# Will this change to a Trainium2 kernel pass its check?

The kernel runs 3 model parts in a row (whispd, granmoe, helium) on the 8 cores of one Trainium2 chip. It is written with Tile and Bass and kept as a source tree under src/, which a build step joins into one file. The check builds it, runs it in the instruction-level simulator with the race detector on, and compares the outputs with a reference. The source before the change passes.

## The change

~~~diff
--- a/src/common/stream.py
+++ b/src/common/stream.py
@@ -1,7 +1,7 @@
 RING = 8
 class Load:
-    def __init__(self, name, dst, src, after=(), ahead=RING):
-        self.name, self.dst, self.src, self.after, self.ahead = name, dst, src, after, ahead
+    def __init__(self, name, dst, src, after=()):
+        self.name, self.dst, self.src, self.after, self.ahead, self.gap = name, dst, src, after, RING, 0
 def slot(k, i):
     return k.sem(f"stream.{i % RING}")
 def complete(k, engine, i):
@@ -14,6 +14,8 @@
             if before >= 0:
                 complete(k, k.sp, before)
         k.sp.dma_start(out=load.dst, in_=load.src).then_inc(slot(k, i), 16)
+        for _ in range(load.gap):
+            k.sp.nop()
 def need(k, engine, index, name):
     complete(k, engine, index[name])
 
--- a/src/granmoe/experts.py
+++ b/src/granmoe/experts.py
@@ -55,11 +55,11 @@
     hidden(k, 0)
     for e in range(1, EXPERTS):
         products(k, e, ORDERS[e][:4], index)
-        if e < 3:
-            fold.matrix(k, e + 1, 0, index)
-        turned(k, e - 1)
-        if e < 3:
-            fold.matrix(k, e + 1, 1, index)
+        for m in (0, 1):
+            if m == 1:
+                turned(k, e - 1)
+            if e == 1:
+                fold.matrix(k, 3, m, index)
         products(k, e, ORDERS[e][4:], index)
         hidden(k, e)
         down(k, e - 1, index)
--- a/src/pace.py
+++ b/src/pace.py
@@ -1,17 +1,11 @@
 STEPS = (
-    ("wco.0", 5, ()),
-    ("wco.3", 3, ()),
-    ("wup.0", 8, (("kv.vals", 6),)),
-    ("wu0.4", 3, ()),
-    ("wd0.2", 8, (("cross.mix_t", 1),)),
-    ("wu1.4", 3, ()),
-    ("wd1.2", 8, (("mlp.part", 2),)),
-    ("wg2.0", 8, (("hand.act", 1), ("hand.dve", 1))),
+    ("wco.0", 5, 3),
+    ("wg0.0", 5, 8),
+    ("k_cache.0", 8, 0),
 )
 def set(loads):
-    steps, ahead = {name: (n, after) for name, n, after in STEPS}, loads[0].ahead
+    steps, (ahead, gap) = {name: (n, gap) for name, n, gap in STEPS}, (loads[0].ahead, 0)
     for load in loads:
-        ahead, after = steps.pop(load.name, (ahead, ()))
-        load.ahead, load.after = ahead, (*after, *load.after)
+        load.ahead, load.gap = ahead, gap = steps.pop(load.name, (ahead, gap))
     assert not steps, steps
 
--- a/src/schedule.py
+++ b/src/schedule.py
@@ -117,8 +117,9 @@
     tables.logs(k)
     mlp.down(k, index)
     handover.scatter(k)
+    fold.expert(k, 1, index)
     handover.emit(k)
-    fold.expert(k, 1, index)
+    fold.expert(k, 2, index)
 def granmoe(k, index):
     cache.zeros(k)
     exchange.blank_elsewhere(k, k.t.y0_rest, k.t.y1, k.t.y2)
~~~

## Review

The change moves the fold calls in src/schedule.py around lines 117 to 124. What is the order of calls in lines 1 to 80 of the schedule, and where are the loads built and paced?

~~~text
$ cat -n src/schedule.py | sed -n '1,80p'
1	from src import pace
2	from src.common import consts, exchange, stream, tables, vectors, warm
3	from src.common.order import wait
4	from src.granmoe import combine, experts, fold
5	from src.granmoe import loads as granmoe_loads
6	from src.granmoe import tokens as granmoe_tokens
7	from src.helium import attend, cache, output
8	from src.helium import loads as helium_loads
9	from src.helium import qkv as helium_qkv
10	from src.helium import tokens as helium_tokens
11	from src.whispd import biases, cross_attn, cross_kv, cross_q, handover, loads, mlp, norms, out_proj, qkv, self_attn
12	NORM = 28
13	def emit(k):
14	    every = loads.weights(k) + granmoe_loads.weights(k) + helium_loads.caches(k) + helium_loads.weights(k)
15	    pace.set(every)
16	    index = {load.name: i for i, load in enumerate(every)}
17	    enter(k, every)
18	    whispd(k, index)
19	    granmoe(k, index)
20	    helium(k, index)
21	    settle(k)
22	def enter(k, every):
23	    stream.issue(k, every, 0, 1)
24	    vectors.fetch(k, k.sp, "gain", loads.group(k, "gain"))
25	    stream.issue(k, every, 1)
26	    tables.logs(k)
27	    k.locate()
28	    vectors.fetch(k, k.pool, "keys", loads.group(k, "keys"))
29	    consts.emit(k)
30	    consts.below_keys(k, 0, 3)
31	    vectors.fetch(k, k.pool, "values", loads.group(k, "values"))
32	    vectors.fetch(k, k.pool, "out", loads.below_x(k))
33	    exchange.meet(k)
34	    for name in ("cross", "mlp"):
35	        vectors.fetch(k, k.pool, name, loads.group(k, name))
36	    vectors.fetch(k, k.pool, "granmoe", granmoe_loads.vectors(k))
37	    vectors.fetch(k, k.pool, "helium", helium_loads.vectors(k))
38	def whispd(k, index):
39	    self_attention(k, index)
40	    cross_attention(k, index)
41	    feed_forward(k, index)
42	def self_attention(k, index):
43	    t = k.t
44	    wait(k, k.pe, ("consts.pool", 1), ("consts.dve", 2))
45	    warm.spin(k, 30, bank=3)
46	    norms.statistics(k, index)
47	    norms.normalize(k)
48	    cross_kv.turned(k, 0, index)
49	    cross_kv.lifted(k, 0)
50	    norms.first_gains(k)
51	    qkv.seed(k)
52	    biases.keys(k)
53	    norms.turn_in(k)
54	    cross_kv.product_keys(k, 0, index)
55	    cross_kv.keys_copied(k, 0)
56	    consts.below_keys(k, 3, 8)
57	    cross_kv.product_values(k, 0, index)
58	    cross_kv.values_copied(k, 0)
59	    qkv.queries(k, index)
60	    qkv.keys(k, index)
61	    cross_kv.turned(k, 1, index)
62	    cross_kv.lifted(k, 1)
63	    self_attn.scores(k)
64	    self_attn.maxima(k)
65	    consts.below_keys(k, 8, 12)
66	    qkv.values(k, index)
67	    self_attn.rows(k)
68	    biases.values(k)
69	    self_attn.shift(k)
70	    self_attn.mix(k)
71	    cross_kv.product_keys(k, 1, index)
72	    self_attn.turned(k)
73	    cross_kv.keys_copied(k, 1)
74	    out_proj.gather(k, "heads", t.mix_t, t.mix_all, ("self.dve", 7))
75	    source_tiles(k, index)
76	    out_proj.project(k, "heads", index, "wo", t.mix_all)
77	def source_tiles(k, index):
78	    for i in range(1, 6):
79	        if i < 5:
80	            cross_kv.turned(k, i + 1, index)
~~~

The change rewrites the loop over experts in src/granmoe/experts.py. Which tiles, banks and semaphores do products, hidden, turned and down use there?

~~~text
$ cat -n src/granmoe/experts.py | sed -n '1,80p'
1	from src.common import exchange
2	from src.common.kinds import FN, MUL
3	from src.common.matmul import chain
4	from src.common.order import wait
5	from src.common.stream import need
6	from src.common.transpose import turn
7	from src.granmoe import fold, tokens
8	from src.granmoe.config import EXPERTS
9	from src.granmoe.loads import block
10	ORDERS = (tokens.ORDER, *((2, 3, 4, 5, 0, 1),) * (EXPERTS - 1))
11	def products(k, e, slots, index):
12	    t, ring, order = k.t, e % 2, ORDERS[e]
13	    seen = {(w, block(slot)) for w in ("wg", "wu") for slot in order[: order.index(slots[0])]}
14	    for slot in slots:
15	        if e == 0:
16	            wait(k, k.pe, ("mlp.act", 2), ("mlp.part", 2))
17	            tokens.ready(k, k.pe, slot)
18	        if slot == 0:
19	            wait(k, k.pe, ("moe.fd", 4 * e + 4))
20	        for w, bank, done, used in (("wg", 4, "moe.g", "moe.silu"), ("wu", 6, "moe.u", "moe.hid")):
21	            if slot == order[0] and e >= 2:
22	                wait(k, k.pe, (used, e - 1))
23	            if (w, block(slot)) not in seen:
24	                need(k, k.pe, index, f"{w}{e}.{block(slot)}")
25	                seen.add((w, block(slot)))
26	            last = k.pe.matmul(k.ps[bank + ring][:, :], lhsT=t.h_m[:, slot, :], rhs=getattr(t, f"{w}{e}")[:, slot, :], start=slot == order[0], stop=slot == order[-1], skip_group_check=True)
27	            if slot == order[-1]:
28	                last.then_inc(k.sem(done), 1)
29	def hidden(k, e):
30	    t, ring = k.t, e % 2
31	    wait(k, k.act, ("moe.g", e + 1), ("moe.hid", max(e - 1, 0)), ("moe.rs", 2))
32	    k.act.activation(out=t.silu[:, ring, :], in_=k.ps[4 + ring][:, :], func=FN.Silu, scale=t.moe_rstd[:, 0:1]).then_inc(k.sem("moe.silu"), 1)
33	    wait(k, k.dve, ("moe.u", e + 1), ("moe.silu", e + 1), ("moe.t", max(e - 1, 0)), ("moe.gated", 1))
34	    k.dve.scalar_tensor_tensor(out=t.hidden[:, ring, :], in0=k.ps[6 + ring][:, :], scalar=t.gated[:, e : e + 1], in1=t.silu[:, ring, :], op0=MUL, op1=MUL).then_inc(k.sem("moe.hid"), 1)
35	def turned(k, e):
36	    t, ring = k.t, e % 2
37	    wait(k, k.pe, ("moe.hid", e + 1), ("moe.hid_t", max(e - 1, 0)))
38	    turn(k.pe, [(k.pb[2 + ring][:, 128 * c : 128 * c + 128], t.hidden[:, ring, c:512:4]) for c in range(4)], t.ident).then_inc(k.sem("moe.t"), 1)
39	    wait(k, k.dve, ("moe.t", e + 1))
40	    if e == 0:
41	        exchange.left(k, k.dve, *((name, exchange.WITHIN) for name in ("slices", "heads", "heads2")))
42	    k.dve.tensor_copy(out=t.hidden_t[:, ring], in_=k.pb[2 + ring][:, 0:512].rearrange("f (c t) -> f c t", c=4)).then_inc(k.sem("moe.hid_t"), 1)
43	def down(k, e, index):
44	    t = k.t
45	    wait(k, k.pe, ("moe.hid_t", e + 1))
46	    for n in (0, 1):
47	        for c in range(4):
48	            if n == 0:
49	                need(k, k.pe, index, f"wd{e}.{c}")
50	            last = chain(k.pe, k.ps[n][:, :], [(t.hidden_t[:, e % 2, c, :], getattr(t, f"wd{e}")[:, c, 512 * n : 512 * n + 512])], opens=e == 0 and c == 0)
51	        if e == EXPERTS - 1:
52	            last.then_inc(k.sem("moe.y"), 1)
53	def emit(k, index):
54	    products(k, 0, ORDERS[0], index)
55	    hidden(k, 0)
56	    for e in range(1, EXPERTS):
57	        products(k, e, ORDERS[e][:4], index)
58	        if e < 3:
59	            fold.matrix(k, e + 1, 0, index)
60	        turned(k, e - 1)
61	        if e < 3:
62	            fold.matrix(k, e + 1, 1, index)
63	        products(k, e, ORDERS[e][4:], index)
64	        hidden(k, e)
65	        down(k, e - 1, index)
66	    turned(k, EXPERTS - 1)
67	    down(k, EXPERTS - 1, index)
~~~

The change drops the after conditions in src/pace.py and the ahead argument of Load. Where in src/ are Load, after, ahead, pace and fold used?

~~~text
$ grep -rnE 'Load\(|ahead|after|pace|fold|complete\(' src
src/pace.py:12:    steps, ahead = {name: (n, after) for name, n, after in STEPS}, loads[0].ahead
src/pace.py:14:        ahead, after = steps.pop(load.name, (ahead, ()))
src/pace.py:15:        load.ahead, load.after = ahead, (*after, *load.after)
src/schedule.py:1:from src import pace
src/schedule.py:4:from src.granmoe import combine, experts, fold
src/schedule.py:15:    pace.set(every)
src/schedule.py:107:    fold.expert(k, 0, index)
src/schedule.py:108:    consts.emit_folds(k)
src/schedule.py:121:    fold.expert(k, 1, index)
src/common/arena.py:2:from types import SimpleNamespace
src/common/arena.py:21:    t = SimpleNamespace()
src/common/stream.py:3:    def __init__(self, name, dst, src, after=(), ahead=RING):
src/common/stream.py:4:        self.name, self.dst, self.src, self.after, self.ahead = name, dst, src, after, ahead
src/common/stream.py:7:def complete(k, engine, i):
src/common/stream.py:11:        for name, count in load.after:
src/common/stream.py:13:        for before in sorted({i - load.ahead, i - RING}):
src/common/stream.py:15:                complete(k, k.sp, before)
src/common/stream.py:18:    complete(k, engine, index[name])
src/common/consts.py:29:def emit_folds(k):
src/common/consts.py:32:        for out, rows, n in ((t.fold24, 96, 24), (t.fold16, 128, 16), (t.fold3, 24, 3)):
src/common/plan.py:10:    ("fold24", [96, 24], BF16),
src/common/plan.py:11:    ("fold16", [128, 16], BF16),
src/common/plan.py:12:    ("fold3", [24, 3], BF16),
src/common/context.py:1:from types import SimpleNamespace
src/common/context.py:17:        self.at = SimpleNamespace(
src/whispd/handover.py:27:        chain(k.pe, k.ps[2 + bank][0:OWN, 0 : hi - lo], [(t.fold24[:], t.slices[:, lo:hi])], opens=True).then_inc(k.sem("hand.pe"), 1)
src/whispd/out_proj.py:18:def gather(k, name, src, out, after):
src/whispd/out_proj.py:19:    wait(k, k.pool, after)
src/whispd/loads.py:24:    return [Load(f"{dst}.{i}", w[:, n * i : n * i + n, :], src[:, n * i : n * i + n, :]) for i in range(pieces)]
src/whispd/loads.py:27:    mem = [Load(f"mem.{a}", k.t.mem[:, a:b, :], mem[:, a:b, :]) for a, b in ((0, 1), (1, 3), (3, 6))]
src/whispd/loads.py:29:    down = [Load(f"wdown.{m}", k.t.wdown[:, m, :], down[:, m, :]) for m in range(6)]
src/whispd/loads.py:31:        Load("x", k.t.x[0:96], k.ins["whispd_x"].rearrange("(p r) d -> r p d", p=2)),
src/granmoe/experts.py:7:from src.granmoe import fold, tokens
src/granmoe/experts.py:59:            fold.matrix(k, e + 1, 0, index)
src/granmoe/experts.py:62:            fold.matrix(k, e + 1, 1, index)
src/granmoe/loads.py:16:                out += [Load(f"{short}{e}.{s + c}", dst[:, s + c : s + c + 2, :], rows[:, c : c + 2, :]) for c in range(0, n, 2)]
src/granmoe/loads.py:18:        out += [Load(f"wd{e}.{c}", dst[:, c, :], rows[:, c, :]) for c in range(4)]
src/granmoe/combine.py:20:        chain(k.pe, k.ps[n][0:3, :], [(t.fold3[:], t.x2_in[:, 512 * n : 512 * n + 512])], opens=True).then_inc(k.sem("x2.pe"), 1)
src/granmoe/combine.py:35:        chain(k.pe, k.ps[n][0:16, :], [(t.fold16[:], t.y1_in[:, 512 * n : 512 * n + 512])], opens=True).then_inc(k.sem("y1.pe"), 1)
src/helium/loads.py:15:        out += [Load(f"{name}_cache.{n}", dst[:, 8 * n : 8 * n + 8, :], src[:, 8 * n : 8 * n + 8, :], READ_OUT) for n in range(3)]
(43 lines in all)
~~~

The grep showed that pace.set puts the pace conditions in front of those already in load.after and that src/helium/loads.py line 15 passes READ_OUT as the fourth field; the pace conditions were the guards of wup.0, wd0.2, wd1.2 and wg2.0. Where does src/common/plan.py place the tiles that these loads fill?

~~~text
$ cat -n src/common/plan.py | sed -n '1,80p'
1	from src.common.arena import lay
2	from src.common.kinds import BF16
3	PLACES, END = lay("consts", 0, [
4	    ("ident", [128, 128], BF16),
5	    ("seat", [97, 96], BF16),
6	    ("ones", [1, 192], BF16),
7	    ("quarter", [1, 96], BF16),
8	    ("mask", [96, 288], BF16),
9	    ("mask_t", [96, 3, 96], BF16),
10	    ("fold24", [96, 24], BF16),
11	    ("fold16", [128, 16], BF16),
12	    ("fold3", [24, 3], BF16),
13	    ("batch", [64, 24], BF16),
14	    ("ones_col", [128, 1], BF16),
15	])
~~~

The lines of src/common/plan.py place the constants alone and not the weight tiles, so the question of placement stays open. Which files in src/ call lay, and which names do they lay at which offsets?

~~~text
$ grep -rnE 'lay\(|PLACES|END\b' src
src/main.py:17:        k = Context(tc, ins, psum, shared.PLACES + whispd_plan.PLACES + granmoe_plan.PLACES + helium_plan.PLACES)
src/common/arena.py:5:FIRST, END = 16512, 229344
src/common/arena.py:11:assert FIRST + _at <= END, FIRST + _at
src/common/arena.py:12:def lay(region, start, rows):
src/common/arena.py:33:        nc.sbuf_tensor("slab", [128, END - FIRST], mybir.dt.uint8),
src/common/plan.py:3:PLACES, END = lay("consts", 0, [
src/whispd/plan.py:4:STREAM, _ = lay("stream", 0, [
src/whispd/plan.py:17:CONSTS, CONSTS_END = lay("consts", shared.END, [
src/whispd/plan.py:24:STATE, STATE_END = lay("state", 0, [
src/whispd/plan.py:52:OVER_X, _ = lay("state", AT["x"], [("probs_c", [128, 3, 12, 96], BF16)])
src/whispd/plan.py:53:OVER_PROBS, _ = lay("state", AT["x"], [("quarter_x", [96, 768], F32)])
src/whispd/plan.py:54:OVER_KEYS, _ = lay("state", AT["keys_c"], [
src/whispd/plan.py:58:OWN, OVER_END = lay("state", AT["keys_c"] + 7680, [("own", [24, 768], BF16)])
src/whispd/plan.py:60:assert OVER_END <= AT["values_c"]
src/whispd/plan.py:61:OVER_MEM, _ = lay("state", AT["mem_t"] + 1536, [("y0_rest", [64, 768], BF16)])
src/whispd/plan.py:62:PLACES = STREAM + CONSTS + STATE + OWN + OVER_MEM + OVER_X + OVER_PROBS + OVER_KEYS
src/granmoe/plan.py:4:EXPERTS, _ = lay("experts", 0, [(f"{n}{e}", [128, 4, 1024] if n == "wd" else [128, 8, 512], BF16) for e in range(4) for n in ("wg", "wu", "wd")])
src/granmoe/plan.py:5:CONSTS, CONSTS_END = lay("consts", before.CONSTS_END, [
src/granmoe/plan.py:14:LOW, LOW_END = lay("state", 0, [
src/granmoe/plan.py:21:assert LOW_END <= before.AT["keys_c"]
src/granmoe/plan.py:22:HIGH, HIGH_END = lay("state", before.AT["keys_c"], [
src/granmoe/plan.py:27:assert HIGH_END <= before.AT["keys_c"] + 7680
src/granmoe/plan.py:28:FAR, FAR_END = lay("state", before.AT["values_c"], [
src/granmoe/plan.py:33:assert FAR_END <= before.AT["mem_t"] + 1536
src/granmoe/plan.py:34:FOLD, _ = lay("state", before.STATE_END, [("repeat", [128, 2, 512], BF16)])
src/granmoe/plan.py:35:PLACES = EXPERTS + CONSTS + LOW + HIGH + FAR + FOLD
src/helium/plan.py:5:STREAM, _ = lay("stream", 0, [
src/helium/plan.py:22:CONSTS, _ = lay("consts", before.CONSTS_END, [
src/helium/plan.py:31:LOW, LOW_END = lay("state", before.LOW_END, [
src/helium/plan.py:47:assert LOW_END <= whispd.AT["keys_c"]
src/helium/plan.py:48:PLACES = STREAM + CONSTS + LOW
~~~

Region stream is laid at offset 0 both by src/whispd/plan.py line 4 and by src/helium/plan.py line 5, and experts is a region of its own. Which whispd tiles lie in stream, at which offsets?

~~~text
$ cat -n src/whispd/plan.py | sed -n '1,62p'
1	from src.common import plan as shared
2	from src.common.arena import lay
3	from src.common.kinds import BF16, F32
4	STREAM, _ = lay("stream", 0, [
5	    ("wq", [128, 6, 192], BF16),
6	    ("wk", [128, 6, 192], BF16),
7	    ("wv", [128, 6, 192], BF16),
8	    ("mem", [128, 6, 768], BF16),
9	    ("wck", [128, 6, 192], BF16),
10	    ("wcv", [128, 6, 192], BF16),
11	    ("wo", [128, 6, 768], BF16),
12	    ("wcq", [128, 6, 192], BF16),
13	    ("wco", [128, 6, 768], BF16),
14	    ("wup", [128, 6, 768], BF16),
15	    ("wdown", [128, 6, 768], BF16),
16	])
17	CONSTS, CONSTS_END = lay("consts", shared.END, [
18	    ("rows", [1, 3456], BF16),
19	    ("gains_in", [128, 36], BF16),
20	    ("gains", [128, 36], F32),
21	    ("k_bias", [128, 2, 3], F32),
22	    ("v_bias", [128, 2, 192], BF16),
23	])
24	STATE, STATE_END = lay("state", 0, [
25	    ("x", [97, 2, 768], BF16),
26	    ("xn", [96, 2, 768], BF16),
27	    ("h_t", [128, 6, 192], BF16),
28	    ("ln_stats", [96, 2, 2, 6], F32),
29	    ("ln_mean", [96, 2, 2], F32),
30	    ("ln_rstd", [96, 2], F32),
31	    ("ln_shift", [96, 1], F32),
32	    ("neg", [96, 3], BF16),
33	    ("neg9", [96, 9], F32),
34	    ("inverse", [96, 3], F32),
35	    ("queries", [128, 3, 96], BF16),
36	    ("keys", [128, 3, 192], BF16),
37	    ("values", [96, 2, 3, 65], BF16),
38	    ("probs", [96, 2, 288], BF16),
39	    ("mixed", [96, 192], BF16),
40	    ("mix_t", [32, 576], BF16),
41	    ("mix_all", [128, 6, 96], BF16),
42	    ("queries_c", [128, 3, 96], BF16),
43	    ("keys_c", [128, 12, 3, 128], BF16),
44	    ("values_c", [128, 12, 208], BF16),
45	    ("mem_t", [128, 2, 6, 128], BF16),
46	    ("mix_t2", [32, 576], BF16),
47	    ("mix_all2", [128, 6, 96], BF16),
48	    ("slices", [96, 768], BF16),
49	    ("y0", [128, 768], BF16),
50	])
51	AT = {name: at for name, _, _, _, at in STATE}
52	OVER_X, _ = lay("state", AT["x"], [("probs_c", [128, 3, 12, 96], BF16)])
53	OVER_PROBS, _ = lay("state", AT["x"], [("quarter_x", [96, 768], F32)])
54	OVER_KEYS, _ = lay("state", AT["keys_c"], [
55	    ("hid_t", [128, 6, 96], BF16),
56	    ("part", [96, 768], BF16),
57	])
58	OWN, OVER_END = lay("state", AT["keys_c"] + 7680, [("own", [24, 768], BF16)])
59	AT |= {name: at for name, _, _, _, at in OVER_KEYS}
60	assert OVER_END <= AT["values_c"]
61	OVER_MEM, _ = lay("state", AT["mem_t"] + 1536, [("y0_rest", [64, 768], BF16)])
62	PLACES = STREAM + CONSTS + STATE + OWN + OVER_MEM + OVER_X + OVER_PROBS + OVER_KEYS
~~~

The stream region has two plans laid over each other. Which helium tiles lie in it, at which offsets?

~~~text
$ cat -n src/helium/plan.py | sed -n '1,50p'
1	from src.common.arena import lay
2	from src.common.kinds import BF16, F32
3	from src.granmoe import plan as before
4	from src.whispd import plan as whispd
5	STREAM, _ = lay("stream", 0, [
6	    ("wq_h", [128, 16, 256], BF16),
7	    ("wk_h", [128, 16, 128], BF16),
8	    ("wv_h", [128, 16, 128], BF16),
9	    ("k_cache", [128, 24, 128], BF16),
10	    ("v_cache", [128, 24, 128], BF16),
11	    ("woh", [128, 16, 256], BF16),
12	    ("keys_t", [128, 24, 130], BF16),
13	    ("q_sparse", [128, 1560], BF16),
14	    ("x2_in", [24, 1024], BF16),
15	    ("x2", [24, 1024], BF16),
16	    ("mix_ht", [128, 2, 24], BF16),
17	    ("mix_hall", [128, 16, 24], BF16),
18	    ("y_t", [128, 2, 24], BF16),
19	    ("y_own", [24, 256], BF16),
20	    ("y2", [24, 8, 256], BF16),
21	])
22	CONSTS, _ = lay("consts", before.CONSTS_END, [
23	    ("hel_gain_in", [128, 16], BF16),
24	    ("hel_gain", [128, 16], F32),
25	    ("cos_in", [128, 1], BF16),
26	    ("sin_in", [128, 1], BF16),
27	    ("turn_by", [128, 4], F32),
28	    ("turned_cos", [128, 128], BF16),
29	    ("turn_all", [128, 128], BF16),
30	])
31	LOW, LOW_END = lay("state", before.LOW_END, [
32	    ("h_h", [128, 16, 24], BF16),
33	    ("squares", [128, 192], BF16),
34	    ("hel_rstd", [128, 24], F32),
35	    ("qk_t", [128, 72], BF16),
36	    ("v_t", [128, 24], BF16),
37	    ("v_new", [24, 128], BF16),
38	    ("hel_max", [64, 1], F32),
39	    ("hel_sum", [64, 1], F32),
40	    ("weights", [64, 129], F32),
41	    ("shares", [64, 129], BF16),
42	    ("shares_t", [128, 24, 2], BF16),
43	    ("newest", [64, 24], BF16),
44	    ("newest_t", [24, 24, 2], BF16),
45	    ("ones_all", [128, 128], BF16),
46	])
47	assert LOW_END <= whispd.AT["keys_c"]
48	PLACES = STREAM + CONSTS + LOW
~~~

READ_OUT is the after field of the cache loads. What does it hold, and in which order do the helium loads stand?

~~~text
$ cat -n src/helium/loads.py | sed -n '1,50p'
1	from src.common.stream import Load
2	READ_OUT = (("kv.pv", 6),)
3	READ_OUT2 = (("cq.pe", 1), ("heads2.pe", 2))
4	def vectors(k):
5	    t = k.t
6	    rows = [(t.hel_gain_in[:].rearrange("p (h c) -> p h c", h=2), k.ins["helium_g_a"].rearrange("(h p c) -> p h c", h=2, c=8))]
7	    for out, name in ((t.cos_in, "cos"), (t.sin_in, "sin")):
8	        src = k.ins["helium_" + name].rearrange("o i -> i o")
9	        rows += [(out[odd:128:2, :], src) for odd in (0, 1)]
10	    return rows
11	def caches(k):
12	    out = []
13	    for name in ("k", "v"):
14	        src, dst = k.ins[f"helium_{name}_past"].rearrange("b o s e -> s (b o) e"), getattr(k.t, name + "_cache")
15	        out += [Load(f"{name}_cache.{n}", dst[:, 8 * n : 8 * n + 8, :], src[:, 8 * n : 8 * n + 8, :], READ_OUT) for n in range(3)]
16	    return out
17	def weights(k):
18	    t, out = k.t, []
19	    for name, pieces in (("q", 4), ("k", 2), ("v", 2)):
20	        src = k.ins["helium_w_" + name].rearrange("(h p c) n -> p h c n", h=2, c=8)
21	        dst = getattr(t, f"w{name}_h")[:].rearrange("p (h c) n -> p h c n", h=2)
22	        n = 16 // pieces
23	        for i in range(pieces):
24	            h, c = divmod(n * i, 8)
25	            out.append(Load(f"w{name}_h.{i}", dst[:, h, c : c + n, :], src[:, h, c : c + n, :], READ_OUT))
26	    after, src = (*READ_OUT2, ("x2", 16)), k.ins["helium_w_o"].rearrange("(j p) n -> p j n", p=128)
27	    out += [Load(f"woh.{i}", t.woh[:, 4 * i : 4 * i + 4, :], src[:, 4 * i : 4 * i + 4, :], after) for i in range(4)]
28	    return out
~~~

The change calls fold.expert and fold.matrix, whose definitions no printed line has shown. What do the lines of src/granmoe/fold.py hold?

~~~text
$ grep -rnE . src/granmoe/fold.py
1:from src.common.kinds import ADD, FN, MUL
2:from src.common.order import wait
3:from src.common.stream import need
4:from src.granmoe.loads import block
5:REPEAT = 6
6:def matrix(k, e, m, index):
7:    t, w = k.t, ("wg", "wu")[m]
8:    rows = getattr(t, f"{w}{e}")
9:    need(k, k.act, index, f"{w}{e}.{block(REPEAT)}")
10:    need(k, k.dve, index, f"{w}{e}.{block(0)}")
11:    for c in (0, 1):
12:        n = 4 * e + 2 * m + c
13:        gain = lambda slot: t.moe_gain[:, slot : slot + 1]
14:        wait(k, k.act, ("moe.fd", max(n - 1, 0)), ("moe.gain", 1))
15:        k.act.activation(out=t.repeat[:, n % 2, :], in_=rows[:, REPEAT + c, :], func=FN.Copy, scale=gain(REPEAT + c)).then_inc(k.sem("moe.fa"), 1)
16:        wait(k, k.dve, ("moe.fa", n + 1), ("moe.gain", 1))
17:        k.dve.scalar_tensor_tensor(out=rows[:, c, :], in0=rows[:, c, :], scalar=gain(c), in1=t.repeat[:, n % 2, :], op0=MUL, op1=ADD).then_inc(k.sem("moe.fd"), 1)
18:def expert(k, e, index):
19:    for m in (0, 1):
20:        matrix(k, e, m, index)
~~~

matrix in src/granmoe/fold.py numbers its halves n from 8 to 11 for expert 2 and 12 to 15 for expert 3, so moe.fd keeps its sequence. wo lies at 20736 to 29952 and k_cache at 16384 to 22528 in region stream, both sharing bytes; k_cache waits on kv.pv. Who increments kv.pv, and where does it stand on its engine?

~~~text
$ grep -rnE . src/whispd/cross_kv.py
1:from src.common import exchange
2:from src.common.matmul import chain
3:from src.common.order import wait
4:from src.common.stream import need
5:from src.common.transpose import turn
6:from src.whispd import biases
7:from src.whispd.config import E, HEADS, WIDE
8:from src.whispd.qkv import pair_and_third
9:OWN = 6
10:PIECES = ((0, 4), (4, 6))
11:KEYS = (6, 0, 6, 5, 6, 5)
12:VALUES = (0, 2, 3, 2, 3, 2)
13:def values(t, i):
14:    return t.values_c[:, i, 0 : HEADS * WIDE].rearrange("p (h e) -> p h e", h=HEADS)
15:def turned(k, i, index):
16:    t = k.t
17:    need(k, k.pe, index, f"mem.{(0, 1, 1, 3, 3, 3)[i]}")
18:    wait(k, k.pe, ("kv.mem_t", i))
19:    turn(k.pe, [(k.pb[7][:, c * 128 : c * 128 + 128], t.mem[:, i, c:768:6]) for c in range(6)], t.ident).then_inc(k.sem("kv.turned"), 1)
20:def lifted(k, i):
21:    t = k.t
22:    wait(k, k.act, ("kv.turned", i + 1), ("kv.pv", max(i - 1, 0)))
23:    k.act.copy(out=t.mem_t[:, i % 2], in_=k.pb[7][:, 0:768].rearrange("p (c r) -> p c r", c=6)).then_inc(k.sem("kv.mem_t"), 1)
24:def product_keys(k, i, index):
25:    t, ps, mem_t = k.t, k.ps[KEYS[i]], k.t.mem_t[:, i % 2]
26:    if i == 0:
27:        need(k, k.pe, index, "wck.0")
28:        wait(k, k.pe, ("bias.dve", 2))
29:    wait(k, k.pe, ("kv.keys", max(2 * i - 2, 0)), ("kv.mem_t", i + 1))
30:    for n, (out, cols) in enumerate(pair_and_third(ps, 128)):
31:        last = chain(k.pe, out, [(t.wck[:, c, cols], mem_t[:, c, :]) for c in range(6)], opens=n == 0)
32:    last.then_inc(k.sem("kv.pk"), 1)
33:def product_values(k, i, index):
34:    t, mem_t = k.t, k.t.mem_t[:, i % 2]
35:    if i == 0:
36:        need(k, k.pe, index, "wcv.0")
37:    wait(k, k.pe, ("kv.vals", max(i - 1, 0)), ("kv.mem_t", i + 1))
38:    chain(k.pe, k.ps[VALUES[i]][:, 0:192], [(mem_t[:, c, :], t.wcv[:, c, :]) for c in range(6)], opens=True).then_inc(k.sem("kv.pv"), 1)
39:def keys_copied(k, i):
40:    wait(k, k.dve, ("kv.pk", i + 1), ("bias.dve", 2))
(53 lines in all)
~~~

The reader of wo is requested by src/schedule.py line 76, after source_tiles. Which engine reads wo in out_proj.project, and what does it wait on and increment?

~~~text
$ cat -n src/whispd/out_proj.py | sed -n '1,60p'
1	from src.common import exchange
2	from src.common.kinds import ds
3	from src.common.matmul import chain, row
4	from src.common.order import wait
5	from src.common.stream import need
6	from src.whispd.config import B_CO, ROWS
7	HALVES = ((0, 0, 512), (1, 512, 768))
8	def seed_x(k, index):
9	    need(k, k.pe, index, "x")
10	    wait(k, k.pe, ("vec.out", 32), ("consts.pool", 4), ("bias.dve", 3), ("kv.keys", 4))
11	    x = k.t.x[:].rearrange("q p d -> q (p d)")
12	    for bank, lo, hi in HALVES:
13	        chain(k.pe, k.ps[bank][0:ROWS, 0 : hi - lo], [(k.t.seat[:], x[:, ds(k.at.pe_half + lo, hi - lo)])], opens=True)
14	def seed_bias(k):
15	    wait(k, k.pe, ("vec.mlp", 80), ("ln_c.dve", 5), ("ln_c.act", 3))
16	    for bank, lo, hi in HALVES:
17	        row(k.pe, k.ps[bank][0:ROWS, 0 : hi - lo], k.t.ones[0:1, 0:96], k.t.rows[0:1, B_CO + lo : B_CO + hi])
18	def gather(k, name, src, out, after):
19	    wait(k, k.pool, after)
20	    exchange.within_half(k, name, lambda g, member: (out[32 * g : 32 * g + 32].rearrange("p j q -> p (j q)"), src[:]))
21	def project(k, name, index, weights, mixed):
22	    w = getattr(k.t, weights)
23	    for i in range(6):
24	        need(k, k.pe, index, f"{weights}.{i}")
25	    exchange.landed(k, k.pe, name, exchange.WITHIN)
26	    for bank, lo, hi in HALVES:
27	        chain(k.pe, k.ps[bank][0:ROWS, 0 : hi - lo], [(mixed[:, j, :], w[:, j, lo:hi]) for j in range(6)]).then_inc(k.sem(name + ".pe"), 1)
28	def residual(k, name):
29	    return [(k.ps[bank][0:ROWS, 0 : hi - lo], lo, [(name + ".pe", bank + 1)]) for bank, lo, hi in HALVES]
~~~

Line 38 of src/whispd/cross_kv.py increments kv.pv on the PE engine, and src/whispd/out_proj.py line 27 reads wo there later. Which other waits or transfers are put on k.sp in src/?

~~~text
$ grep -rnE '\.sp\b|nc\.sync|kv\.pv' src
src/main.py:21:        nc.sync.dma_start(out=y2[:, :], in_=k.t.y2[:].rearrange("b r c -> b (r c)"))
src/main.py:23:        nc.sync.dma_start(out=y1[:, :], in_=k.t.y1[:])
src/schedule.py:24:    vectors.fetch(k, k.sp, "gain", loads.group(k, "gain"))
src/common/stream.py:12:            k.sp.wait_ge(k.sem(name), count)
src/common/stream.py:15:                complete(k, k.sp, before)
src/common/stream.py:16:        k.sp.dma_start(out=load.dst, in_=load.src).then_inc(slot(k, i), 16)
src/common/context.py:7:        self.pe, self.act, self.dve, self.pool, self.sp = nc.tensor, nc.scalar, nc.vector, nc.gpsimd, nc.sync
src/whispd/cross_kv.py:22:    wait(k, k.act, ("kv.turned", i + 1), ("kv.pv", max(i - 1, 0)))
src/whispd/cross_kv.py:38:    chain(k.pe, k.ps[VALUES[i]][:, 0:192], [(mem_t[:, c, :], t.wcv[:, c, :]) for c in range(6)], opens=True).then_inc(k.sem("kv.pv"), 1)
src/whispd/cross_kv.py:43:    wait(k, k.act, ("kv.pv", i + 1))
src/helium/loads.py:2:READ_OUT = (("kv.pv", 6),)
~~~

No SP line in src/ other than those of the stream adds a compute wait, so once the change drops the pace waits, k_cache and v_cache follow kv.pv alone. Does the check report a race on the bytes of wo?

## Verdict

1. The change drops the pace waits on kv.vals, cross.mix_t, mlp.part, hand.act and hand.dve, adds SP nops, and moves the folds of experts 1, 2 and 3.
2. Folds: the order of n stays 0 to 15 and both halves of expert 3 precede its products; fold.py lines 14 and 16 guard repeat, experts.py line 19 guards the products. The early wg2 and wu2 loads now wait on transfers alone, so no cycle was found.
3. Counts: each load still waits for load i-8 on its slot (stream.py line 13), so the slot counts stay in sequence.
4. Memory in region stream: wo starts at 6912+9216+2304+2304=20736 and ends at 29952. k_cache starts at 8192+4096+4096=16384 and ends at 22528; v_cache ends at 28672. k_cache.2 (20480 to 22528) and the v_cache loads overwrite wo.
5. READ_OUT is kv.pv 6, incremented by PE in source_tiles (schedule.py line 75). PE reads wo later, in out_proj.project (line 76), after heads has landed.
6. Before, SP waited at wd0.2 for cross.mix_t 1, ahead of the caches. Now SP has no wait that covers that read; nops and transfer time give no order.
7. The placement of x2_in and the tiles written by cache.py was not followed and stays open. The heaviest risk is wo against the cache loads: it should fire as a data race.

Forecast: data race.

## The check

~~~text
tile_stack_whispd_granmoe_helium.py: 47 modules, 1657 lines
E   concourse.bass_interp.WorkerRaceCondition: Worker process crashed during simulation: 5 (exit code 1), 7 (exit code 1), 8 (exit code 1)
E   Worker 5 raised bass_rust.RaceCondition: Single-core race (core 4)
E   READ(timed_kernel/wo_111) without proper synchronization with prior op WRITE(timed_kernel/k_cache_186) that updates stream.4 to 176, but this READ only waited on stream.4 >= 32. The prior op is SDMA packets on HWDGE queue of SP (qSPDynamicHW) engines 0,1,2,3,4,5,6,7,8,9,10,11,12,13,14,15 (#86 on engine 0).
E   Prior Instruction I-891 :  SP DMACopy wait:S[stream.4]>=160 out=[dt.bfloat16@timed_kernel/k_cache_186_set+2048:[[3072, 128], [128, 8], [1, 128]]] in=[dt.bfloat16@helium_k_past_set+262144:[[128, 128], [16384, 8], [1, 128]]] queue=qSPDynamicHW mode=Copy oob_is_err=True cce_op=AluOpType.bypass single_packet=False ant_dge_precooked=True  update:S[stream.4]+=16 layer=timed_kernel
E   Current Instruction I-7122 :  PE Matmult wait:S[heads]>=32 out=[dt.float32@banks_set:[[4096, 96], [1, 512]]] in=[dt.bfloat16@timed_kernel/wo_111_set:[[4608, 128], [1, 512]], dt.bfloat16@timed_kernel/mix_all_137_set:[[576, 128], [1, 96]]] start_tensor_calc=False stop_tensor_calc=False tile_size=(128, 128) tile_position=(0, 0)  layer=timed_kernel
E   Prior WRITE AP: PhysicalAccessPattern(ap=[[3072, 128], [128, 8], [1, 128]], offset=2048, dtype=dt.bfloat16, dynamic_ap_info=None, memref='timed_kernel/k_cache_186', memsetref='timed_kernel/k_cache_186_set', shape_register=None, bass_ap=None)
E   Current READ AP: PhysicalAccessPattern(ap=[[4608, 128], [1, 512]], offset=0, dtype=dt.bfloat16, dynamic_ap_info=None, memref='timed_kernel/wo_111', memsetref='timed_kernel/wo_111_set', shape_register=None, bass_ap=None)
E   Shadow view of prior WRITE:504
E   Shadow view of current READ:523
E   Prior Instruction Traceback:
E     File "test_sim_stack_whispd_granmoe_helium.py", line 1161, in test_tile_stack_whispd_granmoe_helium
E       _rtest()
E     File "test_sim_stack_whispd_granmoe_helium.py", line 867, in test_tile_stack_whispd_granmoe_helium
E       _ret = tile_stack_whispd_granmoe_helium_kernel(tc, ins, outs)
E     File "src/main.py:19, in tile_stack_whispd_granmoe_helium_kernel
E       schedule__emit(k)
E     File "src/schedule.py:17, in schedule__emit
E       schedule__enter(k, every)
E     File "src/schedule.py:25, in schedule__enter
E       common_stream__issue(k, every, 1)
E     File "src/common/stream.py:16, in common_stream__issue
E       k.sp.dma_start(out=load.dst, in_=load.src).then_inc(common_stream__slot(k, i), 16)
E   Current Instruction Traceback:
E     File "test_sim_stack_whispd_granmoe_helium.py", line 1161, in test_tile_stack_whispd_granmoe_helium
E       _rtest()
E     File "test_sim_stack_whispd_granmoe_helium.py", line 867, in test_tile_stack_whispd_granmoe_helium
E       _ret = tile_stack_whispd_granmoe_helium_kernel(tc, ins, outs)
E     File "src/main.py:19, in tile_stack_whispd_granmoe_helium_kernel
E       schedule__emit(k)
E     File "src/schedule.py:18, in schedule__emit
E       schedule__whispd(k, index)
E     File "src/schedule.py:39, in schedule__whispd
E       schedule__self_attention(k, index)
E     File "src/schedule.py:76, in schedule__self_attention
E       whispd_out_proj__project(k, "heads", index, "wo", t.mix_all)
E     File "src/whispd/out_proj.py:27, in whispd_out_proj__project
E       common_matmul__chain(k.pe, k.ps[bank][0:whispd_config__ROWS, 0 : hi - lo], [(mixed[:, j, :], w[:, j, lo:hi]) for j in range(6)]).then_inc(k.sem(name + ".pe"), 1)
E     File "src/common/matmul.py:4, in common_matmul__chain
E       last = pe.matmul(out, lhsT=lhs_t, rhs=rhs, start=opens and i == 0, stop=i == len(pairs) - 1, skip_group_check=True)
E   caused by RuntimeError: in instruction I-7122: OpDebugInfo(OpDebugInfoData { op_name: None, tensorizer_id: None, filename: Some("tile_stack_whispd_granmoe_helium.py"), lineno: Some(245), bass_funcname: Some("common_matmul__chain"), kernel_name: Some("test_tile_stack_whispd_granmoe_helium:timed_kernel"), 
E   (The other workers' errors are in this exception's `raised`, and on stderr.)
1 failed
~~~

## Finding the cause

The check reports a data race: PE reads wo in the heads product while k_cache.2, load slot stream.4, writes the same bytes. Which tiles does src/helium/cache.py write in region stream, and what do those writes wait on?

~~~text
$ grep -rnE . src/helium/cache.py
1:from src.common.kinds import ADD, FREE, MUL
2:from src.common.order import wait
3:from src.common.stream import need
4:from src.common.transpose import turn
5:from src.helium.config import E
6:GROUP = 8
7:def zeros(k):
8:    wait(k, k.pool, ("mlp.down", 2))
9:    for i, (tensor, value) in enumerate(((k.t.q_sparse, 0.0), (k.t.ones_all, 1.0))):
10:        wait(k, k.pool, ("cache.zero", i))
11:        k.pool.memset(tensor[:], value).then_inc(k.sem("cache.zero"), 1)
12:def rotation(k):
13:    t, dve, d = k.t, k.dve, k.sem("rot.dve")
14:    even, odd = slice(0, 127, 2), slice(1, 128, 2)
15:    wait(k, dve, ("vec.helium", 80))
16:    dve.tensor_copy(out=t.hel_gain[:], in_=t.hel_gain_in[:]).then_inc(d, 1)
17:    dve.tensor_reduce(out=t.turn_by[:, 0:1], in_=t.ident[:, even], axis=FREE, op=ADD).then_inc(d, 1)
18:    dve.tensor_copy(out=t.turn_by[:, 3:4], in_=t.cos_in[:]).then_inc(d, 1)
19:    dve.wait_ge(d, 3)
20:    dve.tensor_scalar(out=t.turn_by[:, 1:2], in0=t.turn_by[:, 0:1], scalar1=2.0, scalar2=-1.0, op0=MUL, op1=ADD).then_inc(d, 1)
21:    dve.wait_ge(d, 4)
22:    dve.tensor_tensor(out=t.turn_by[:, 2:3], in0=t.turn_by[:, 1:2], in1=t.sin_in[:], op=MUL).then_inc(d, 1)
23:    dve.tensor_scalar(out=t.turned_cos[:], in0=t.ident[:], scalar1=t.turn_by[:, 3:4], scalar2=None, op0=MUL).then_inc(d, 1)
24:    dve.wait_ge(d, 6)
25:    for out, src in ((even, odd), (odd, even)):
26:        dve.scalar_tensor_tensor(out=t.turn_all[:, out], in0=t.ident[:, src], scalar=t.turn_by[:, 2:3], in1=t.turned_cos[:, out], op0=MUL, op1=ADD).then_inc(d, 1)
27:def keys(k, n, index):
28:    t, bank = k.t, k.pb[5 + n]
29:    need(k, k.pe, index, f"k_cache.{n}")
30:    turn(k.pe, [(bank[:, E * i : E * i + E], t.k_cache[:, GROUP * n + i, :]) for i in range(GROUP)], t.ident).then_inc(k.sem("cache.turned"), 1)
31:    engine = k.act if n == 1 else k.dve
32:    wait(k, engine, ("cache.turned", n + 1), ("mlp.down", 2))
33:    copy = engine.copy if n == 1 else engine.tensor_copy
34:    copy(out=t.keys_t[:, GROUP * n : GROUP * n + GROUP, 0:E], in_=bank[:, :].rearrange("e (b s) -> e b s", b=GROUP)).then_inc(k.sem("cache.copied" if n == 1 else "cache.copied_dve"), 1)
~~~

The x2_in and x2 tiles lie over wup by the two plans, and their writers are in src/granmoe/combine.py. Which waits stand before their transfers?

~~~text
$ cat -n src/granmoe/combine.py | sed -n '1,60p'
1	from src.common import exchange
2	from src.common.kinds import ADD, MUL
3	from src.common.matmul import chain
4	from src.common.order import wait
5	from src.granmoe.config import FACTOR
6	def part(k):
7	    t = k.t
8	    for n in (0, 1):
9	        wait(k, k.dve, ("moe.y", n + 1), ("moe.eighth", 2))
10	        cols = slice(512 * n, 512 * n + 512)
11	        k.dve.scalar_tensor_tensor(out=t.part_m[:, cols], in0=k.ps[n][:, :], scalar=FACTOR, in1=t.eighth[:, cols], op0=MUL, op1=ADD).then_inc(k.sem("moe.part"), 1)
12	def scatter_helium(k):
13	    wait(k, k.pool, ("moe.part", 2))
14	    exchange.scatter(k, "x2_in", k.t.x2_in[:], k.t.part_m[1:49:2, :], "R (S i) c -> S (R i) c")
15	def gather_helium(k):
16	    t = k.t
17	    exchange.landed(k, k.pe, "x2_in")
18	    wait(k, k.pe, ("moe.part", 2))
19	    for n in (0, 1):
20	        chain(k.pe, k.ps[n][0:3, :], [(t.fold3[:], t.x2_in[:, 512 * n : 512 * n + 512])], opens=True).then_inc(k.sem("x2.pe"), 1)
21	    wait(k, k.act, ("x2.pe", 1))
22	    k.act.copy(out=t.x2_own[:, 0:512], in_=k.ps[0][0:3, :]).then_inc(k.sem("x2.act"), 1)
23	    wait(k, k.dve, ("x2.pe", 2))
24	    k.dve.tensor_copy(out=t.x2_own[:, 512:1024], in_=k.ps[1][0:3, :]).then_inc(k.sem("x2.dve"), 1)
25	    wait(k, k.pool, ("x2.act", 1), ("x2.dve", 1))
26	    exchange.gather(k, "x2", t.x2[:], t.x2_own[:], "R i c -> S (R i) c")
27	def scattered(k):
28	    exchange.landed(k, k.pool, "x2")
29	    exchange.scatter(k, "y1_in", k.t.y1_in[:], k.t.part_m[:], "R (S i) c -> S (R i) c")
30	def output(k):
31	    t = k.t
32	    exchange.landed(k, k.pe, "y1_in")
33	    wait(k, k.pe, ("x2.act", 1), ("x2.dve", 1))
34	    for n in (0, 1):
35	        chain(k.pe, k.ps[n][0:16, :], [(t.fold16[:], t.y1_in[:, 512 * n : 512 * n + 512])], opens=True).then_inc(k.sem("y1.pe"), 1)
36	    for n in (0, 1):
37	        wait(k, k.act, ("y1.pe", n + 1))
38	        k.act.copy(out=t.y1_own[:, 512 * n : 512 * n + 512], in_=k.ps[n][0:16, :]).then_inc(k.sem("y1.act"), 1)
39	    wait(k, k.pool, ("y1.act", 2))
40	    exchange.to_root(k, "y1", lambda rank: (t.y1[16 * rank : 16 * rank + 16], t.y1_own[:]))
~~~

The lines of src/helium/cache.py and src/granmoe/combine.py show keys_t copied and q_sparse cleared behind mlp.down, and the x2_in scatter behind moe.part, with no pace wait among them. Does a wait of the cache loads for heads.pe close the reported race?

The message names PE at src/whispd/out_proj.py line 27, reading wo in the heads product, and the SP transfer of k_cache.2 (wait stream.4 at 160, raising it to 176), with nothing that orders the two. In region stream wo occupies 20736 to 29952, and k_cache (16384 to 22528) lies partly on it and v_cache (22528 to 28672) wholly. READ_OUT in src/helium/loads.py line 2 is kv.pv 6, which PE raises in source_tiles (src/schedule.py line 75), before the product at line 76. In the old src/pace.py SP waited for cross.mix_t 1 at wd0.2, ahead of the caches. The change removed the after conditions from STEPS, so SP can issue the cache loads before PE has read wo.

~~~diff
--- a/src/helium/loads.py
+++ b/src/helium/loads.py
@@ -1,5 +1,5 @@
 from src.common.stream import Load
-READ_OUT = (("kv.pv", 6),)
+READ_OUT = (("kv.pv", 6), ("heads.pe", 2))
 READ_OUT2 = (("cq.pe", 1), ("heads2.pe", 2))
 def vectors(k):
     t = k.t
~~~

The check likely passes: heads.pe reaches 2 when both column halves of the heads product have read wo, each cache load then follows that read, and the loads that the product needs stand earlier on SP, so the new wait likely causes no deadlock.

~~~text
tile_stack_whispd_granmoe_helium.py: 47 modules, 1657 lines
Relative error of output 0 in the simulator: 4.685e-03
Relative error of output 1 in the simulator: 5.063e-03
Relative error of output 2 in the simulator: 6.052e-03
1 passed
~~~

## Why

In region stream, wo occupies 20736 to 29952, and k_cache.2 (20480 to 22528) and v_cache (22528 to 28672) overlap it. READ_OUT in src/helium/loads.py held kv.pv 6 alone, and PE raises kv.pv in product_values, ahead of the heads product that reads wo. The old src/pace.py also made SP wait for kv.vals, cross.mix_t, mlp.part, hand.act and hand.dve before loads ahead of the caches; the change removed these waits together, and the runs do not isolate which of them ordered the read. The check then raised RaceCondition between the k_cache.2 write and the wo read. With heads.pe 2 added to READ_OUT, and nothing else altered, it passed.

In these runs the cache loads over wo held with the old pace waits earlier on SP or with heads.pe 2 of their own, and failed with kv.pv 6 as their one compute wait.

Read before the verdict: src/schedule.py:1-80, src/granmoe/experts.py:1-80, src/common/plan.py:1-80, src/whispd/plan.py:1-62, src/helium/plan.py:1-50, src/helium/loads.py:1-50, src/whispd/out_proj.py:1-60.
